# Will this change to a Trainium2 kernel pass its check?

The kernel runs 3 model parts in a row (unet, mamba780, pythia1b) on the 8 cores of one Trainium2 chip. It is written with Tile and Bass and kept as a source tree under src/, which a build step joins into one file. The check builds it, runs it in the instruction-level simulator with the race detector on, and compares the outputs with a reference. The source before the change passes.

## The change

~~~diff
--- a/src/common/stream.py
+++ b/src/common/stream.py
@@ -2,12 +2,11 @@
 TURN = 48
 def ring(k, i):
     return k.sem(f"w{i % RING}")
-def issue(k, first, loads, queue=None):
-    queue = queue or k.sp
+def issue(k, first, loads):
     for i, parts in enumerate(loads, first):
         assert len(parts) == 3
         if i >= RING:
-            queue.wait_ge(ring(k, i), TURN * (i // RING))
+            k.sp.wait_ge(ring(k, i), TURN * (i // RING))
         for dst, src in parts:
-            queue.dma_start(out=dst, in_=src).then_inc(ring(k, i), 16)
+            k.sp.dma_start(out=dst, in_=src).then_inc(ring(k, i), 16)
 
--- a/src/mamba/output.py
+++ b/src/mamba/output.py
@@ -4,7 +4,7 @@
 from src.common.stream import RING, TURN, ring
 from src.common.turn import columns, turn
 from src.mamba.config import EPS, INNER, LAST
-from src.unet.plan import L_WO
+from src.mamba.plan import L_O
 def residual_rows(k, bank_a, bank_b):
     s, a = k.sb, k.act
     wide, fold, x = bank_a[:].bitcast(BF), bank_b[:].bitcast(BF), s["xrow"]
@@ -33,7 +33,7 @@
     by_pool(k, out).then_inc(pool, 1)
 def partial24(k, bank):
     s, pe, a, p = k.sb, k.pe, k.act, k.pool
-    pe.wait_ge(ring(k, L_WO), TURN * (L_WO // RING + 1))
+    pe.wait_ge(ring(k, L_O), TURN * (L_O // RING + 1))
     pe.wait_ge(k.sem("mg.t"), 1)
     for m in range(3):
         for n in range(3):
--- a/src/mamba/plan.py
+++ b/src/mamba/plan.py
@@ -29,8 +29,8 @@
     ("rs", (P, 3), F32), ("rs24", (24, 1), F32), ("pickx", (P, 80), F32)])
 PLAN += pack("UG", 12288, [("pb2", (P, CH), BF)])
 FIRST = UNET_LOADS
-L_Z, L_ZX, L_U, L_UX, L_BC, L_BCX, L_KP = range(FIRST, FIRST + 7)
-LOADS = FIRST + 7
+L_Z, L_ZX, L_U, L_UX, L_BC, L_BCX, L_KP, L_O = range(FIRST, FIRST + 8)
+LOADS = FIRST + 8
 def _rows(dst, src):
     by = src.rearrange("(r q) n -> r q n", q=160)
     return [(dst[:, 0:8], src.rearrange("(r q) n -> q r n", q=160)[0:128])] + [(dst[:, 8 + h], by[:, 128 + h : 160 : 2]) for h in range(2)]
--- a/src/schedule.py
+++ b/src/schedule.py
@@ -26,8 +26,6 @@
     conv.block2(k)
     after_gather(k, 1)
     stream.issue(k, unet.L_QS, weights[unet.L_QS :])
-    k.act.wait_ge(arrival(k, 1, "B"), 16)
-    stream.issue(k, unet.L_WO, mamba.output_loads(k), k.act)
     warm(k, 20, k.ps[0])
     conv.convolve2(k)
     conv.block3(k)
@@ -45,6 +43,8 @@
     prep.repeats(k)
     k.pe.wait_ge(k.sem("un.h"), 8)
     warm(k, 14, k.ps[5])
+    after_gather(k, 3)
+    stream.issue(k, mamba.L_O, mamba.output_loads(k))
     output.project(k)
     p_prep.columns(k, k.ps[5])
     p_prep.keys(k, (k.ps[0], k.ps[1]), k.ps[7])
--- a/src/unet/plan.py
+++ b/src/unet/plan.py
@@ -54,8 +54,8 @@
     ("ptc", (P, 4, 512), BF, "MA", 12288),
     ("yT", (P, CHUNKS, 384), BF, "YT", 0),
 ]
-L_C1, L_C2, L_Q, L_QS, L_K, L_KS, L_V, L_VS, L_O, L_WO = 0, 3, 6, 7, 8, 9, 10, 11, 12, 13
-LOADS = 14
+L_C1, L_C2, L_Q, L_QS, L_K, L_KS, L_V, L_VS, L_O = 0, 3, 6, 7, 8, 9, 10, 11, 12
+LOADS = 13
 def _rows(dst, src):
     by = src.rearrange("(r q) n -> r q n", q=160)
     return [(dst[:, 0:8], src.rearrange("(r q) n -> q r n", q=160)[0:128])] + [(dst[:, 8 + h], by[:, 128 + h : 160 : 2]) for h in range(2)]
@@ -72,6 +72,6 @@
     last = w["o"].rearrange("(k q) n -> k q n", q=320)[:, 128:192].rearrange("k (x h) n -> k x (h n)", h=2)
     wo = s["wo"]
     out.append([(wo[:, 0:8:2], by[0:128]), (wo[:, 1:8:2], by[192:320]), (wo[:, 8:10].rearrange("p h n -> p (h n)"), last)])
-    assert len(out) == LOADS - 1
+    assert len(out) == LOADS
     return out
 
~~~

## Review

The change moves the output weight load from the act queue after arrival 1 B to the sp queue after gather 3, and renumbers the ring slots. What order of calls does src/schedule.py set around both places, and what does after_gather wait for?

~~~text
$ cat -n src/schedule.py | sed -n '1,80p'
1	from src.common import arena, stream
2	from src.common.exchange import GAIN, PIECES, arrival, on_rank0_wait, sends_done
3	from src.common.kernel import BF
4	from src.common.warm import warm
5	from src.common.tables import EXP, GELU, SILU, SQRT, load_table
6	from src.mamba import conv as m_conv, decay, gate, norm, output as m_output, plan as mamba, prep, proj, rows, ssd
7	from src.pythia import attention as p_attention, ffn, norm as p_norm, output as p_output, plan as pythia, prep as p_prep, qkv as p_qkv
8	from src.unet import attention, conv, load, output, plan as unet
9	def after_gather(k, n):
10	    k.sp.wait_ge(arrival(k, n, "B"), 16 * (n // 2 + 1))
11	def unet_layer(k):
12	    load.dmas(k)
13	    weights = unet.loads(k)
14	    stream.issue(k, 0, weights[0 : unet.L_C2])
15	    load.turn(k)
16	    prep.columns_begin(k)
17	    prep.masks(k)
18	    conv.block1(k)
19	    load.late_dmas(k)
20	    k.act.wait_ge(arrival(k, 0, "B"), 16)
21	    prep.dmas(k)
22	    warm(k, 22, k.ps[7])
23	    conv.convolve1(k)
24	    after_gather(k, 0)
25	    stream.issue(k, unet.L_C2, weights[unet.L_C2 : unet.L_QS])
26	    conv.block2(k)
27	    after_gather(k, 1)
28	    stream.issue(k, unet.L_QS, weights[unet.L_QS :])
29	    k.act.wait_ge(arrival(k, 1, "B"), 16)
30	    stream.issue(k, unet.L_WO, mamba.output_loads(k), k.act)
31	    warm(k, 20, k.ps[0])
32	    conv.convolve2(k)
33	    conv.block3(k)
34	    after_gather(k, 2)
35	    stream.issue(k, mamba.L_Z, mamba.loads(k))
36	    stream.issue(k, pythia.L_KP, pythia.early(k))
37	    k.pool.wait_ge(arrival(k, 2, "B"), 32)
38	    mamba.dt_loads(k)
39	    prep.columns(k, k.ps[7])
40	    prep.diagonals(k)
41	    warm(k, 18, k.ps[5])
42	    attention.run(k, p_prep.dmas)
43	    conv.send(k, 3, "gB", 256)
44	    prep.gains(k)
45	    prep.repeats(k)
46	    k.pe.wait_ge(k.sem("un.h"), 8)
47	    warm(k, 14, k.ps[5])
48	    output.project(k)
49	    p_prep.columns(k, k.ps[5])
50	    p_prep.keys(k, (k.ps[0], k.ps[1]), k.ps[7])
51	def mamba_stream(k, y0):
52	    after_gather(k, 4)
53	    output.own_rows(k, y0)
54	    stream.issue(k, pythia.L_K, pythia.attention(k))
55	    stream.issue(k, pythia.L_UP0, pythia.up(k, 0))
56	    stream.issue(k, pythia.L_UP1, pythia.up(k, 1))
57	def mamba_layer(k, y0):
58	    b = k.ps
59	    k.pe.wait_ge(k.sem("pk.ac"), 6)
60	    output.turn_rows(k)
61	    norm.squares(k)
62	    proj.first(k, (b[3], b[1], b[2]))
63	    proj.dt(k, b[0])
64	    norm.sums(k, b[7])
65	    proj.channels(k, b[4], 512)
66	    decay.steps(k, b[0])
67	    proj.channels(k, b[5], 640)
68	    decay.cumulate(k, b[0])
69	    decay.fades(k, 0, b[7])
70	    norm.spread(k, b[6])
71	    m_conv.pad(k)
72	    decay.fades(k, 1, b[0])
73	    for x in (2, 0, 1, 3, 4):
74	        m_conv.scale(k, x)
75	    decay.fades(k, 2, b[7])
76	    m_conv.taps(k, 0)
77	    decay.fades(k, 3, b[0])
78	    m_conv.taps(k, 1)
79	    decay.fades(k, 4, b[7])
80	    proj.gate(k, b[6], 2, "mn.dv", 2)
~~~

src/schedule.py lines 9-10 show after_gather putting a wait on sp for arrival n B, and line 36 issues pythia.L_KP before the new place of the load at line 47. Which ring slots and which SBUF regions does src/mamba/plan.py give to its loads and to output_loads?

~~~text
$ cat -n src/mamba/plan.py | sed -n '1,80p'
1	from concourse import bass
2	from src.common.arena import pack
3	from src.common.kernel import BF, F32, P
4	from src.mamba.config import BC, CH, CHUNKS, DT, DT_END, EXTRA, LAST, MINE, ROWS, U, WIDTH, Z
5	from src.unet.plan import LOADS as UNET_LOADS
6	KC = CHUNKS + EXTRA
7	PLAN = pack("CONST", 4096, [("tri", (P, 128), F32), ("ones_f", (P, 128), F32), ("mask4", (P, 512), BF), ("mask_f", (P, 512), F32)])
8	PLAN += pack("MW", 0, [("win", (P, KC, WIDTH), BF)])
9	PLAN += pack("CONST", 1632, [("tri_bf", (P, 128), BF), ("dah", (P, 18), BF), ("dal", (P, 18), BF), ("gT24", (P, 3, 32), BF)])
10	PLAN += pack("MO", 0, [("wor", (P, 3, CH), BF)])
11	PLAN += pack("UG", 0, [("rx", (ROWS, 3, CH), BF), ("r24", (96, 2, CH), BF), ("link", (P, 384), BF), ("put2", (P, 2, 128), BF), ("pb", (P, 2, CH), BF),
12	                       ("ssg24", (LAST, 8), F32), ("ssg", (P, 8, 3), F32)])
13	PLAN += pack("UG", 9216, [("yb", (P, 3, 512), BF)])
14	PLAN += pack("UG", 15360, [("p24", (96, 512), BF)])
15	PLAN += pack("MA", 7680, [("rb", (P, 3, CH), BF)])
16	PLAN += pack("UA", 6400, [
17	    ("E", (P, 18, 128), BF), ("vald", (P, 3, MINE), BF), ("vald2", (P, 2, MINE), BF), ("S1", (P, MINE), BF), ("S2", (P, MINE), BF),
18	    ("ysum", (P, 2, MINE), F32)])
19	PLAN += pack("UA", 19456, [("wcol", (P, 10), BF), ("pick", (P, 80), BF)])
20	PLAN += pack("UA", 2560, [("xrow", (LAST, CH), BF), ("xres", (P, 12, LAST), BF)])
21	PLAN += pack("MA", 0, [("sq", (P, CHUNKS, 384), BF)])
22	PLAN += pack("MA", 0, [("sz", (P, 3, MINE), BF), ("mg", (P, 3, MINE), BF), ("gT", (P, 3, 384), BF), ("sqj", (P, MINE), BF)])
23	PLAN += pack("MA", 7680, [("Rb", (P, 384), F32), ("uS", (P, 5, 392), BF), ("valT", (P, 3, 384), BF), ("putT", (P, 384), BF), ("getT", (P, 384), BF)])
24	PLAN += pack("MA", 16992, [
25	    ("dg", (P, 20, 128), BF), ("dskip", (P, 3, 128), BF), ("mvrow", (17, 128), BF), ("trow", (4, 640), BF), ("brow3", (1, 18), BF),
26	    ("gcol", (P, 17), F32), ("tapc", (P, 20), F32), ("b18", (P, 18), F32), ("skc", (P, 3), F32), ("rst", (P, 3), F32),
27	    ("dx", (P, 18), F32), ("dl", (P, 18), F32), ("dt", (P, 18), F32), ("da", (P, 18), F32), ("na", (P, 6), F32), ("nrl", (P, 18), F32),
28	    ("tot", (P, 18), F32), ("er", (P, 18), F32), ("de", (P, 18), F32), ("et", (P, 18), F32), ("ssq", (P, 3), F32),
29	    ("rs", (P, 3), F32), ("rs24", (24, 1), F32), ("pickx", (P, 80), F32)])
30	PLAN += pack("UG", 12288, [("pb2", (P, CH), BF)])
31	FIRST = UNET_LOADS
32	L_Z, L_ZX, L_U, L_UX, L_BC, L_BCX, L_KP = range(FIRST, FIRST + 7)
33	LOADS = FIRST + 7
34	def _rows(dst, src):
35	    by = src.rearrange("(r q) n -> r q n", q=160)
36	    return [(dst[:, 0:8], src.rearrange("(r q) n -> q r n", q=160)[0:128])] + [(dst[:, 8 + h], by[:, 128 + h : 160 : 2]) for h in range(2)]
37	def _extra(dst, src):
38	    last = src[1408:1440].rearrange("(c h) n -> c h n", h=2)
39	    return [(dst[:, 10], src[1280:1408]), (dst[0:96, 11], src[1440:1536]), (dst[0:16, 12:14], last)]
40	def loads(k):
41	    win, w = k.sb["win"], {x: k.ins[f"mamba780_w_{x}"] for x in "zu"}
42	    mine = w["u"][:, bass.ds(k.rank(k.sp) * MINE, MINE)]
43	    out = []
44	    for at, n, src in ((Z, MINE, w["z"]), (U, MINE, mine), (BC, 256, w["u"][:, 3072:3328])):
45	        out += [_rows(win[:, :, at : at + n], src[0:1280]), _extra(win[:, :, at : at + n], src)]
46	    return out
47	def dt_loads(k):
48	    dst, src = k.sb["win"][:, :, DT:DT_END], k.ins["mamba780_w_dt"]
49	    for out, in_ in _rows(dst, src[0:1280]) + _extra(dst, src):
50	        k.pool.dma_start(out=out, in_=in_).then_inc(k.sem("w.dt"), 16)
51	def output_loads(k):
52	    by = k.ins["mamba780_w_o"].rearrange("(m p) n -> p m n", p=128)
53	    return [[(k.sb["wor"][:, m], by[:, m]) for m in range(3)]]
54	def vectors(k):
55	    s, ins = k.sb, {x: k.ins[f"mamba780_{x}"] for x in ("g_a", "taps", "dt_bias", "a_log", "skip", "g_o")}
56	    g, r = ins["g_a"], s["mvrow"]
57	    by = g[0:1280].rearrange("(r q) -> r q", q=160)
58	    out = [(r[0:8, :], by[:, 0:128], False)]
59	    out += [(r[8 + h : 9 + h, :].rearrange("o (r c) -> o r c", r=8), by[:, 128 + h : 160 : 2].unsqueeze(0), True) for h in range(2)]
60	    out += [(r[10:11, :], g[1280:1408].unsqueeze(0), False), (r[11:12, 0:96], g[1440:1536].unsqueeze(0), False)]
61	    out += [(r[12 + h : 13 + h, 0:16], g[1408 + h : 1440 : 2].unsqueeze(0), True) for h in range(2)]
62	    out += [(r[14:17, :], ins["g_o"].rearrange("(m p) -> m p", p=128), False)]
63	    mine = ins["taps"][:, bass.ds(k.rank(k.act) * MINE, MINE)]
64	    out += [(s["trow"][:, 0:384], mine, False), (s["trow"][:, 384:640], ins["taps"][:, 3072:3328], False)]
65	    return out + [(s["brow3"][:, 6 * i : 6 * i + 6], ins[x].unsqueeze(0), False) for i, x in enumerate(("dt_bias", "a_log", "skip"))]
~~~

src/mamba/plan.py lines 31-33 derive the mamba slots from the LOADS of src/unet/plan.py, and MO 0 holds wor. What is RING in src/common/stream.py, and does issue order the writes of one slot by waits?

~~~text
$ cat -n src/common/stream.py | sed -n '1,30p'
1	RING = 8
2	TURN = 48
3	def ring(k, i):
4	    return k.sem(f"w{i % RING}")
5	def issue(k, first, loads, queue=None):
6	    queue = queue or k.sp
7	    for i, parts in enumerate(loads, first):
8	        assert len(parts) == 3
9	        if i >= RING:
10	            queue.wait_ge(ring(k, i), TURN * (i // RING))
11	        for dst, src in parts:
12	            queue.dma_start(out=dst, in_=src).then_inc(ring(k, i), 16)
~~~

src/common/stream.py line 1 sets RING to 8, and lines 9-10 make slot i wait for the full count of the slot eight before it. Hazards to follow are the bytes of wor in MO, the lost act wait on arrival 1 B, the renumbered counts, and sp blocked on gather 3. Where does src/common/arena.py place MO, and which regions overlap it?

~~~text
$ cat -n src/common/arena.py | sed -n '1,80p'
1	from contextlib import contextmanager
2	from src.common.kernel import BF, F32, P
3	BASE, END = 16512, 229344
4	SIZES = dict(CONST=8192, UW=33280, UG=23040, UA=19968, MO=9216, PK=49152, MA=27648, MW=29568, YT=7680, SPARE=4960)
5	START, _at = {}, BASE
6	for _name, _size in SIZES.items():
7	    START[_name] = _at
8	    _at += _size
9	assert _at <= END, _at
10	def pack(region, byte, tensors):
11	    rows = []
12	    for name, shape, dtype in tensors:
13	        size = 2 if dtype == BF else 4
14	        for n in shape[1:]:
15	            size *= n
16	        rows.append((name, shape, dtype, region, byte))
17	        byte += (size + 31) // 32 * 32
18	    assert byte <= SIZES[region], (region, name, byte)
19	    return rows
20	def place(k, plan):
21	    for name, shape, dtype, region, byte in plan:
22	        k.sb[name] = k.nc.alloc_sbuf_tensor_at(name, list(shape), dtype, offset=START[region] + byte)
23	def banks(k):
24	    for i in range(8):
25	        k.ps[i] = k.nc.alloc_psum_tensor(f"bank{i}", [P, 512], F32)
26	@contextmanager
27	def section(k, name, dram=(), engines=("pe", "act", "dve", "pool", "sp")):
28	    k.sb.touched, k.ps.touched, done = frozenset(), frozenset(), {}
29	    with k.tc.tile_critical(name=name, done=done):
30	        yield
31	        tiles = [t[:] for t in (*(k.sb[n] for n in sorted(k.sb.touched)), *(k.ps[i] for i in sorted(k.ps.touched)), *dram)]
32	        for e in engines:
33	            fin = k.sem(f"{name}.{e}")
34	            getattr(k, e).nop().then_inc(fin, 1)
35	            done[(fin, 1)] = tiles
~~~

src/common/arena.py lines 4-8 lay MO out as a region of 9216 bytes between UA and PK, so overlap with wor comes only from tensors packed in MO or from offsets past a region's end. Which tensors does src/ place in MO, and who uses wor?

~~~text
$ grep -rnE '"MO"|"wor"|"PK"|"UW"|START\[|alloc_sbuf' src
src/mamba/output.py:40:            mm = pe.matmul(bank[32 * n : 32 * n + 32, :], s["gT24"][:, m], s["wor"][:, m, 512 * n : 512 * n + 512], start=(m == 0), stop=(m == 2),
src/mamba/rows.py:23:        mm = pe.matmul(bank[:], s["gT"][:, m, 128 * i : 128 * i + 128], s["wor"][:, m, 512 * n : 512 * n + 512], start=(m == 0), stop=(m == 2))
src/mamba/plan.py:10:PLAN += pack("MO", 0, [("wor", (P, 3, CH), BF)])
src/mamba/plan.py:53:    return [[(k.sb["wor"][:, m], by[:, m]) for m in range(3)]]
src/pythia/plan.py:5:PLAN = pack("PK", 0, [("kT", (P, 2, TOK, 128), BF), ("pwq", (P, CHUNKS, HEAD), BF), ("pwk", (P, CHUNKS, HEAD), BF), ("pwv", (P, CHUNKS, HEAD), BF),
src/pythia/plan.py:8:PLAN += pack("UW", 0, [("wup", (P, CHUNKS, 128 * UP), BF)])
src/common/arena.py:7:    START[_name] = _at
src/common/arena.py:22:        k.sb[name] = k.nc.alloc_sbuf_tensor_at(name, list(shape), dtype, offset=START[region] + byte)
src/unet/plan.py:10:    ("wc1", (P, CHUNKS, 3, MINE), BF, "UW", 0),
src/unet/plan.py:11:    ("wc2", (P, CHUNKS, 3, MINE), BF, "UW", 9600),
src/unet/plan.py:12:    ("wq", (P, CHUNKS, 192), BF, "UW", 19200),
src/unet/plan.py:13:    ("wk", (P, CHUNKS, 192), BF, "UW", 23040),
src/unet/plan.py:14:    ("wv", (P, CHUNKS, MINE), BF, "UW", 26880),
src/unet/plan.py:15:    ("wo", (P, CHUNKS, MINE), BF, "UW", 30080),
~~~

MO holds wor alone, and two matmuls read it, src/mamba/output.py line 40 and src/mamba/rows.py line 23, so overlap from tensors packed in MO is closed. Which waits in src/ name a ring slot, a TURN multiple or a LOADS constant, and which of them still count on the old numbers?

~~~text
$ grep -rnE 'ring\(|stream\.issue|L_WO|LOADS|TURN|\.sem\(f?"w[0-9{]|RING' src
src/mamba/output.py:4:from src.common.stream import RING, TURN, ring
src/mamba/output.py:7:from src.unet.plan import L_WO
src/mamba/output.py:36:    pe.wait_ge(ring(k, L_WO), TURN * (L_WO // RING + 1))
src/mamba/plan.py:5:from src.unet.plan import LOADS as UNET_LOADS
src/mamba/plan.py:31:FIRST = UNET_LOADS
src/mamba/plan.py:33:LOADS = FIRST + 7
src/mamba/prep.py:3:from src.common.stream import RING, TURN, ring
src/mamba/prep.py:60:        v.wait_ge(ring(k, i), TURN * (i // RING + 1))
src/pythia/output.py:3:from src.common.stream import RING, TURN, ring
src/pythia/output.py:16:    pe.wait_ge(ring(k, L_PO), TURN * (L_PO // RING + 1))
src/pythia/output.py:22:        pe.wait_ge(ring(k, load), TURN * (load // RING + 1))
src/pythia/plan.py:3:from src.mamba.plan import L_KP, LOADS as MAMBA_LOADS
src/pythia/plan.py:20:L_K, L_Q, L_V, L_VP, L_UP0, L_UP1, L_PO, L_DN0, L_DN1 = range(MAMBA_LOADS, MAMBA_LOADS + 9)
src/pythia/attention.py:2:from src.common.stream import RING, TURN, ring
src/pythia/attention.py:50:    pe.wait_ge(ring(k, L_VP), TURN * (L_VP // RING + 1))
src/pythia/ffn.py:2:from src.common.stream import RING, TURN, ring
src/pythia/ffn.py:9:        pe.wait_ge(ring(k, load), TURN * (load // RING + 1))
src/pythia/qkv.py:2:from src.common.stream import RING, TURN, ring
src/pythia/qkv.py:10:    pe.wait_ge(ring(k, load), TURN * (load // RING + 1))
src/pythia/prep.py:2:from src.common.stream import RING, TURN, ring
src/pythia/prep.py:32:    pe.wait_ge(ring(k, L_KP), TURN * (L_KP // RING + 1))
src/schedule.py:14:    stream.issue(k, 0, weights[0 : unet.L_C2])
src/schedule.py:25:    stream.issue(k, unet.L_C2, weights[unet.L_C2 : unet.L_QS])
src/schedule.py:28:    stream.issue(k, unet.L_QS, weights[unet.L_QS :])
src/schedule.py:30:    stream.issue(k, unet.L_WO, mamba.output_loads(k), k.act)
src/schedule.py:35:    stream.issue(k, mamba.L_Z, mamba.loads(k))
src/schedule.py:36:    stream.issue(k, pythia.L_KP, pythia.early(k))
src/schedule.py:54:    stream.issue(k, pythia.L_K, pythia.attention(k))
src/schedule.py:55:    stream.issue(k, pythia.L_UP0, pythia.up(k, 0))
src/schedule.py:56:    stream.issue(k, pythia.L_UP1, pythia.up(k, 1))
src/schedule.py:127:    stream.issue(k, pythia.L_PO, pythia.last(k))
src/common/stream.py:1:RING = 8
src/common/stream.py:2:TURN = 48
src/common/stream.py:3:def ring(k, i):
src/common/stream.py:4:    return k.sem(f"w{i % RING}")
src/common/stream.py:9:        if i >= RING:
src/common/stream.py:10:            queue.wait_ge(ring(k, i), TURN * (i // RING))
src/common/stream.py:12:            queue.dma_start(out=dst, in_=src).then_inc(ring(k, i), 16)
src/unet/output.py:5:from src.common.stream import RING, TURN, ring
src/unet/output.py:10:    k.pe.wait_ge(ring(k, L_O), TURN * (L_O // RING + 1))
(55 lines in all)
~~~

In the 40 of 55 lines printed, ring waits use the constants, pythia starts at MAMBA_LOADS in src/pythia/plan.py line 20, and src/mamba/output.py line 36 waits for the output load. How does src/common/exchange.py define arrival, who increments it, and on which queue does it send?

~~~text
$ cat -n src/common/exchange.py | sed -n '1,80p'
1	from concourse.replica_groups import get_cc_xor_peer_info
2	from src.common.kernel import CORES
3	PIECES = 64
4	def to_all(k, dst, src, pattern, arrived, local, **sizes):
5	    return k.pool.remote_dma_broadcast_einops(dst, src, remote_sem=arrived, local_sem=local, repeat=pattern, sizes=sizes or None)
6	def deal(k, dst, src, pattern, arrived, local):
7	    return k.pool.remote_dma_broadcast_einops(dst, src, remote_sem=arrived, local_sem=local, rearrange=pattern)
8	def arrival(k, n, piece):
9	    return k.sem(f"ag{n % 2}{piece}")
10	def gather160(k, n, buf, col, wide, fold, cut, sem, value):
11	    width = wide.shape[1]
12	    js = width // 128
13	    local = k.sem("agl")
14	    def straight(piece, a, b):
15	        to_all(k, buf[:, 0:8, col + a : col + b], wide[:, a:b], "R p t -> S p R t", arrival(k, n, piece), local)
16	    k.pool.wait_ge(sem, value - 1)
17	    straight("A", 0, cut)
18	    k.pool.wait_ge(sem, value)
19	    for h in range(2):
20	        to_all(k, buf[:, 8 + h, col : col + width], fold[h : 32 * js : 2, :], "R (j c) t -> S (R c) (j t)", arrival(k, n, "F"), local, j=js)
21	    straight("B", cut, width)
22	def engines(rank):
23	    mask = get_cc_xor_peer_info(rank, rank).peer_dma_mask
24	    return [e for e in range(16) if mask >> e & 1]
25	GAIN = sum(len(engines(r)) for r in range(1, CORES))
26	def to_rank0(k, moves, sem):
27	    for arm in k.pool.switch_core_id(n=128):
28	        r = arm.logical % CORES
29	        if r == 0:
30	            k.pool.nop()
31	            continue
32	        peer = get_cc_xor_peer_info(arm.logical, r)
33	        assert peer.peer_dma_mask == sum(1 << e for e in engines(r))
34	        todo = moves(r)
35	        for i, (dst, src) in enumerate(todo):
36	            mask = sum(1 << e for e in engines(r)[i :: len(todo)])
37	            k.pool.remote_dma(dst, src, k.sem(sem), k.sem("p2p"), peer.peer_pid, peer.peer_routing_id, mask)
38	def on_rank0_wait(k, sem, value):
39	    for arm in k.pool.switch_core_id(n=128):
40	        if arm.logical % CORES == 0:
41	            k.pool.wait_ge(k.sem(sem), value)
42	        else:
43	            k.pool.nop()
44	def sends_done(k, calls):
45	    for arm in k.pool.switch_core_id(n=128):
46	        r = arm.logical % CORES
47	        if r:
48	            k.pool.wait_ge(k.sem("p2p"), calls * len(engines(r)))
49	        else:
50	            k.pool.nop()
~~~

src/common/exchange.py lines 8-21 show arrivals 1 and 3 sharing ag1B, with pool sending pieces A, F and B after a wait on sem. The act wait on arrival 1 B, src/schedule.py line 29, goes away. What do block2, convolve2, block3 and send in src/unet/conv.py put on act, and which waits guard the gathered tiles?

~~~text
$ cat -n src/unet/conv.py | sed -n '1,80p'
1	from src.common.exchange import PIECES, arrival, gather160
2	from src.common.groupnorm import DVE_STEPS, combine, moments, moments_both
3	from src.common.kernel import ACT, ALU, BF
4	from src.common.stream import RING, TURN, ring
5	from src.unet.config import B1, B2, BA, CHUNKS, COL, CUT, G1, G2, GA, S1, S2, ZERO
6	from src.unet import load
7	from src.unet.plan import L_C1, L_C2
8	def convolve(k, c, w, first, g, wide, fold, between=None):
9	    pe, cv = k.pe, k.sem("un.cv")
10	    def taps(chunks, a, b, begin, end):
11	        for j in range(3):
12	            i = first + j
13	            pe.wait_ge(ring(k, i), TURN * (i // RING + 1))
14	            for ch in chunks:
15	                at = COL - 1 + j
16	                mm = pe.matmul(wide[:, a:b], w[:, ch, j, 0:128], g[:, ch, at + a : at + b], start=(begin and j + ch == 0),
17	                               stop=(end and j == 2 and ch == 7), skip_group_check=True)
18	        return mm
19	    pe.wait_ge(arrival(k, c, "A"), 16)
20	    taps(range(8), 0, 256, True, False)
21	    pe.wait_ge(arrival(k, c, "F"), 32)
22	    taps((8, 9), 0, 512, False, False)
23	    pe.wait_ge(arrival(k, c, "B"), 16)
24	    taps(range(8), 256, 512, False, True).then_inc(cv, 1)
25	    if between:
26	        between(k)
27	    for j in range(3):
28	        for ch in range(CHUNKS):
29	            for q in range(4):
30	                at = COL - 1 + j + 128 * q
31	                mm = pe.matmul(fold[32 * q : 32 * q + 32, 0:128], w[:, ch, j, 128:160], g[:, ch, at : at + 128],
32	                               start=(j + ch == 0), stop=(j * CHUNKS + ch == 29), tile_position=(0, 32 * q))
33	    mm.then_inc(cv, 1)
34	def activate(k, n, src0, src1, func):
35	    s, a, h = k.sb, k.act, k.sem("un.h")
36	    if n:
37	        a.wait_ge(k.sem("agl"), PIECES * n)
38	    a.wait_ge(k.sem("gn.dv"), DVE_STEPS * n + 19)
39	    a.activation(s["h0"][:], src0, func, bias=s["gn_bi"][:, 0:1], scale=s["gn_sc"][:, 0:1]).then_inc(h, 1)
40	    a.wait_ge(k.sem("gn.dv"), DVE_STEPS * n + 20)
41	    a.activation(s["h1"][:], src1, func, bias=s["gn_bi"][:, 1:2], scale=s["gn_sc"][:, 1:2]).then_inc(h, 1)
42	def send(k, n, buf, cut):
43	    gather160(k, n, k.sb[buf], COL, k.sb["h0"][:], k.sb["h1"], cut, k.sem("un.h"), 2 * n + 2)
44	def block1(k):
45	    s, vec, v, a = k.sb, k.sb["vec"], k.dve, k.act
46	    wide, fold = k.ps[0][:].bitcast(BF)[:, 0:512], k.ps[1][:].bitcast(BF)[:, 0:128]
47	    v.wait_ge(k.sem("in.pe"), 1)
48	    k.pe.wait_ge(k.sem("in.grp"), 1)
49	    moments_both(k, 0, wide, fold)
50	    load.first_vectors(k)
51	    combine(k, 0, vec[:, G1], vec[:, B1], vec[:, ZERO])
52	    a.wait_ge(k.sem("gn.dv"), 2)
53	    a.copy(s["x0"][:], wide)
54	    a.copy(s["x1"][:], fold)
55	    activate(k, 0, wide, fold, ACT.Silu)
56	    send(k, 0, "gA", CUT)
57	def convolve1(k):
58	    convolve(k, 0, k.sb["wc1"], L_C1, k.sb["gA"], k.ps[4], k.ps[5], load.vectors)
59	def block2(k):
60	    vec, v, cv = k.sb["vec"], k.dve, k.sem("un.cv")
61	    wide, fold = k.ps[4][:], k.ps[5][:, 0:128]
62	    v.wait_ge(k.sem("in.dv"), 9)
63	    for a, src in enumerate((wide, fold)):
64	        v.wait_ge(cv, 1 + a)
65	        moments(k, 1, a, src, vec[:, S1])
66	    combine(k, 1, vec[:, G2], vec[:, B2], vec[:, S1])
67	    activate(k, 1, wide, fold, ACT.Silu)
68	    send(k, 1, "gB", CUT)
69	def convolve2(k):
70	    convolve(k, 1, k.sb["wc2"], L_C2, k.sb["gB"], k.ps[2], k.ps[3])
71	def block3(k):
72	    s, vec, v, cv, dv = k.sb, k.sb["vec"], k.dve, k.sem("un.cv"), k.sem("un.res")
73	    v.wait_ge(k.sem("un.h"), 2)
74	    for a, (out, bank, x) in enumerate((("xn0", k.ps[2][:], "x0"), ("xn1", k.ps[3][:, 0:128], "x1"))):
75	        v.wait_ge(cv, 3 + a)
76	        v.scalar_tensor_tensor(s[out][:], bank, vec[:, S2, a : a + 1], s[x][:], ALU.add, ALU.add).then_inc(dv, 1)
77	        v.wait_ge(dv, 1 + a)
78	        moments(k, 2, a, s[out][:], vec[:, ZERO])
79	    combine(k, 2, vec[:, GA], vec[:, BA], vec[:, ZERO])
80	    activate(k, 2, s["xn0"][:], s["xn1"][:], ACT.Identity)
~~~

In src/unet/conv.py lines 34-41 and 71-80 act in block3 waits for agl and for gn.dv counts that follow un.cv, and un.cv follows arrival 1 on pe at lines 19-24. In src/schedule.py after line 80, do the rows.py matmuls on wor come before or after partial24?

~~~text
$ cat -n src/schedule.py | sed -n '80,150p'
80	    proj.gate(k, b[6], 2, "mn.dv", 2)
81	    gate.copy_z(k, 2, b[6])
82	    k.pool.wait_ge(k.sem("mj.pe"), 6)
83	    rows.residual(k)
84	    output.send_rows(k, y0)
85	    rows.repeat(k)
86	    for x in (2, 3, 4):
87	        m_conv.taps(k, x)
88	    load_table(k, SILU)
89	    for x in range(5):
90	        m_conv.activate(k, x)
91	    ssd.link(k, b[7])
92	    proj.gate(k, b[6], 1, "mg.z", 1)
93	    gate.copy_z(k, 1, b[6])
94	    ssd.turn(k)
95	    ssd.values(k)
96	    k.pe.wait_ge(k.sem("mf.ac"), 16)
97	    proj.gate(k, b[6], 0, "mg.z", 2)
98	    gate.copy_z(k, 0, b[6])
99	    gate.silu(k, 2)
100	    k.pe.wait_ge(k.sem("mf.ac"), 18)
101	    ssd.states(k, b[7], b[0])
102	    for c in (1, 0):
103	        gate.silu(k, c)
104	    ssd.inside(k, 2, b[4])
105	    ssd.carried(k, 2, b[7])
106	    gate.gate(k, 2, b[4])
107	    ssd.inside(k, 1, b[5])
108	    ssd.carried_pe(k, 1, b[0])
109	    ssd.inside(k, 0, b[3])
110	    gate.turn(k, 2, b[6])
111	    ssd.carried_dve(k, 1, b[0])
112	    m_output.partial24(k, b[7])
113	    k.pe.wait_ge(k.sem("mg.t"), 2)
114	    k.pe.wait_ge(k.sem("ms.dv"), 13)
115	    m_output.residual_rows(k, b[4], b[6])
116	    m_output.residual_turn(k, b[0])
117	    for c, bank, out in ((1, b[5], b[1]), (0, b[3], b[2])):
118	        gate.gate(k, c, bank)
119	        gate.turn(k, c, out)
120	    rows.squares_send(k)
121	    p_prep.gains(k)
122	def pythia_layer(k):
123	    b = k.ps
124	    load_table(k, SQRT)
125	    k.sp.wait_ge(k.sem("mo.xp"), 1)
126	    k.sp.wait_ge(k.sem("mg.r24"), 64)
127	    stream.issue(k, pythia.L_PO, pythia.last(k))
128	    m_output.sum24(k, b[6], b[7])
129	    rows.partial_pe(k, 0, b[3])
130	    p_norm.mean(k, b[7])
131	    p_norm.variance(k, b[7])
132	    rows.partial_pe(k, 1, b[4])
133	    load_table(k, EXP)
134	    p_norm.affine(k, 0, "ha")
135	    p_norm.affine(k, 1, "hm")
136	    p_output.begin(k)
137	    for i, bank in enumerate((b[7], b[0], b[1])):
138	        p_qkv.project(k, i, bank)
139	    p_qkv.finish(k, (b[7], b[0], b[1]), b[2])
140	    p_attention.scores(k, b[2], b[0])
141	    p_attention.softmax(k, b[0])
142	    ffn.up(k, b[6], range(0, 4))
143	    rows.partial_pe(k, 2, b[5])
144	    k.pe.wait_ge(k.sem("pq.dv"), 4)
145	    p_attention.turn(k, b[1], b[2])
146	    p_attention.mix(k, b[7])
147	    ffn.up(k, b[6], range(4, 8))
148	    load_table(k, GELU)
149	    m_output.squares_scale(k)
150	    rows.partial_send(k, 0, (b[3], b[4], b[5]))
~~~

src/schedule.py line 112 puts partial24, which waits for the load, before the partial_pe calls at lines 129, 132 and 143, so on pe the wor reads follow one wait. The new sp wait on gather 3 stands inside unet_layer. What does src/unet/output.py wait for on pe before it reads the tiles of gather 3, and what is on sp there?

~~~text
$ cat -n src/unet/output.py | sed -n '1,50p'
1	from src.common.exchange import gather160, to_rank0
2	from src.common.kernel import ALU, BF
3	from src.common.project import folded, pieces
4	from src.common.turn import columns, turn
5	from src.common.stream import RING, TURN, ring
6	from src.unet.config import BO, COL, MINE
7	from src.unet.plan import L_O
8	def project(k):
9	    v, s, o, y, g, w, vec = k.dve, k.sb, k.sem("un.o"), k.sem("un.y"), k.sb["gB"], k.sb["wo"], k.sb["vec"]
10	    k.pe.wait_ge(ring(k, L_O), TURN * (L_O // RING + 1))
11	    pieces(k, 3, 32, 256, 512, [(k.ps[2], lambda ch: w[:, ch, 0:128], lambda ch, a, b: g[:, ch, COL + a : COL + b], o)])
12	    folded(k, k.ps[3], lambda ch: w[:, ch, 128:160], lambda ch, j: g[:, ch, COL + 128 * j : COL + 128 * j + 128], o)
13	    v.wait_ge(o, 1)
14	    v.scalar_tensor_tensor(s["x0"][:], k.ps[2][:], vec[:, BO, 0:1], s["xn0"][:], ALU.add, ALU.add).then_inc(y, 1)
15	    v.wait_ge(o, 2)
16	    v.scalar_tensor_tensor(s["x1"][:], k.ps[3][:, 0:128], vec[:, BO, 1:2], s["xn1"][:], ALU.add, ALU.add).then_inc(y, 1)
17	    gather160(k, 4, s["yT"], 0, s["x0"][:, 0:384], s["x1"], 256, y, 2)
18	def turn_rows(k):
19	    pe, v, s, o, y = k.pe, k.dve, k.sb, k.sem("un.o"), k.sem("un.y")
20	    bank = k.ps[0][:].bitcast(BF)
21	    pe.wait_ge(y, 2)
22	    turn(k, zip(columns(bank, 5), [*columns(s["x0"][:], 4), s["x1"][:]])).then_inc(o, 1)
23	    v.wait_ge(o, 3)
24	    v.tensor_copy(s["xt"][:, :, 0:128], bank[:, 0:512].rearrange("p (i c) -> p i c", i=4)).then_inc(y, 1)
25	    v.tensor_copy(s["xt"][:, :, 128:160], bank[:, 512:640].rearrange("p (j c) -> p j c", j=4)).then_inc(y, 1)
26	def rows_view(dram):
27	    return dram.rearrange("(i p) c -> p i c", p=128)
28	def own_rows(k, dram):
29	    k.sp.wait_ge(k.sem("un.y"), 4)
30	    k.sp.dma_start(out=rows_view(dram)[:, :, 0:MINE], in_=k.sb["xt"][:]).then_inc(k.sem("un.own"), 16)
31	def send_rows(k, dram):
32	    k.pool.wait_ge(k.sem("un.y"), 4)
33	    to_rank0(k, lambda r: [(rows_view(dram)[:, :, MINE * r : MINE * r + MINE], k.sb["xt"][:])], "un.rows")
~~~

src/unet/output.py line 11 passes gather 3 with base count 32 to pieces, and lines 29-30 put an sp wait in own_rows, called from mamba_stream. What counts does src/common/project.py wait for on the pieces of gather 3?

~~~text
$ cat -n src/common/project.py | sed -n '1,40p'
1	from src.common.exchange import arrival
2	ALL = range(10)
3	def pieces(k, n, value, cut, width, products):
4	    def part(product, chunks, a, b, first, last):
5	        bank, lhs, rhs, done = product
6	        for ch in chunks:
7	            mm = k.pe.matmul(bank[:, a:b], lhs(ch), rhs(ch, a, b), start=(first and ch == 0), stop=(last and ch == 7), skip_group_check=True)
8	        if last and done is not None:
9	            mm.then_inc(done, 1)
10	    k.pe.wait_ge(arrival(k, n, "A"), value)
11	    for p in products:
12	        part(p, range(8), 0, cut, True, False)
13	    k.pe.wait_ge(arrival(k, n, "F"), 2 * value)
14	    for p in products:
15	        part(p, (8, 9), 0, width, False, False)
16	    k.pe.wait_ge(arrival(k, n, "B"), value)
17	    for p in products:
18	        part(p, range(8), cut, width, False, True)
19	def whole(k, bank, lhs, rhs, done):
20	    for ch in ALL:
21	        mm = k.pe.matmul(bank, lhs(ch), rhs(ch), start=(ch == 0), stop=(ch == 9))
22	    mm.then_inc(done, 1)
23	def folded(k, bank, lhs, rhs, done):
24	    for ch in ALL:
25	        for j in range(4):
26	            mm = k.pe.matmul(bank[32 * j : 32 * j + 32, 0:128], lhs(ch), rhs(ch, j), start=(ch == 0), stop=(ch == 9), tile_position=(0, 32 * j))
27	    mm.then_inc(done, 1)
~~~

src/common/project.py line 16 has pe wait for the same ag1B count of 32. Which sp instructions stand anywhere in src/, so that the queue ahead of and behind the new wait on gather 3 is complete?

~~~text
$ grep -rnE 'k\.sp\b|\bsp\.|nc\.sync' src
src/mamba/rows.py:58:    k.sp.wait_ge(k.sem("mr.y"), j + 1)
src/mamba/rows.py:60:        k.sp.dma_start(out=dst, in_=src).then_inc(k.sem("mo.own"), 16)
src/mamba/plan.py:42:    mine = w["u"][:, bass.ds(k.rank(k.sp) * MINE, MINE)]
src/schedule.py:10:    k.sp.wait_ge(arrival(k, n, "B"), 16 * (n // 2 + 1))
src/schedule.py:125:    k.sp.wait_ge(k.sem("mo.xp"), 1)
src/schedule.py:126:    k.sp.wait_ge(k.sem("mg.r24"), 64)
src/schedule.py:154:    k.sp.wait_ge(k.sem("un.own"), 16)
src/schedule.py:172:    k.sp.wait_ge(k.sem("mo.own"), 16 * 9)
src/schedule.py:180:    with k.tc.If(k.rank(k.sp) == 0):
src/schedule.py:181:        k.nc.sync.dma_start(out=k.outs[i], in_=dram[:, :])
src/schedule.py:199:    k.nc.sync.dma_start(out=k.outs[2], in_=k.sb["y2row"][:])
src/common/stream.py:6:    queue = queue or k.sp
src/common/kernel.py:18:        self.pe, self.act, self.dve, self.pool, self.sp = nc.tensor, nc.scalar, nc.vector, nc.gpsimd, nc.sync
src/unet/output.py:29:    k.sp.wait_ge(k.sem("un.y"), 4)
src/unet/output.py:30:    k.sp.dma_start(out=rows_view(dram)[:, :, 0:MINE], in_=k.sb["xt"][:]).then_inc(k.sem("un.own"), 16)
src/unet/plan.py:64:    odd = k.rank(k.sp) % 2
src/unet/load.py:13:    k.sp.dma_start(out=s["xt"][:], in_=ins["unet_x"].rearrange("(i p) c -> p i c", p=128)).then_inc(ld, 16)
src/unet/load.py:14:    k.sp.dma_start(out=s["groups_f"][:], in_=table[:, 128:640]).then_inc(k.sem("in.g"), 16)
~~~

src/pythia/prep.py line 32 waits by the constant, and the sp grep over src/ shows nothing printed that gather 3 needs behind the new wait. src/mamba/output.py line 36 follows the renumbered slot.

## Verdict

1. The wor load moves from act, slot 13, to sp, slot 20, behind gather 3; the six mamba weight loads and L_KP move down one slot. LOADS stays 13 + 8 = 21, so pythia's slots stay.
2. Bytes: MO (arena.py line 7) holds wor alone in the grep. partial24 waits for w4 at 48 * (20 // 8 + 1) = 144, after slots 4, 12 and 20; partial_pe follows on pe (schedule.py lines 112, 129).
3. Counts: stream.py line 10 holds slot 20 until w4 reaches 96, which needs slots 4 and 12. The pe wait for slot 12 at 96 (unet/output.py line 10) therefore cannot be met early. Mamba prep.py line 60 and pythia prep.py line 32 use the constants.
4. Lost act wait: convolve2 puts nothing on act; block3's activate waits for gn.dv at DVE_STEPS * 2 + 19, which follows un.cv and arrival 1 on pe (conv.py lines 23, 38, 75).
5. Gather 3: sp waits for ag1B at 32, the count pe takes in project.py line 16. Its send (schedule.py line 43) precedes the wait, and the sp grep shows no earlier need for a later sp instruction, so no cycle.
6. The heaviest risk is the shared w4 count, closed in step 3. The detector's own rules were not read; that remains open with small weight. The kernel likely passes.

Forecast: passes.

## The check

~~~text
tile_stack_unet_mamba780_pythia1b.py: 39 modules, 1823 lines
Relative error of output 0 in the simulator: 2.764e-03
Relative error of output 1 in the simulator: 4.701e-03
Relative error of output 2 in the simulator: 5.452e-03
1 passed
~~~

## What the pass rests on

The check passed with all three outputs within tolerance. The wait in partial24 on slot L_O appears to carry the ordering of the wor load before its pe reads. Which files of lib/concourse define RaceCondition and SemaphoreRace?

~~~text
$ grep -rnE 'RaceCondition|SemaphoreRace|race_detect' lib/concourse
(library or docs, not printed)
~~~

After the passing change, what lines in src/mamba/output.py hold the wait on slot L_O?

~~~text
$ cat -n src/mamba/output.py | sed -n '32,44p'
32	    k.pool.wait_ge(dv, value)
33	    by_pool(k, out).then_inc(pool, 1)
34	def partial24(k, bank):
35	    s, pe, a, p = k.sb, k.pe, k.act, k.pool
36	    pe.wait_ge(ring(k, L_O), TURN * (L_O // RING + 1))
37	    pe.wait_ge(k.sem("mg.t"), 1)
38	    for m in range(3):
39	        for n in range(3):
40	            mm = pe.matmul(bank[32 * n : 32 * n + 32, :], s["gT24"][:, m], s["wor"][:, m, 512 * n : 512 * n + 512], start=(m == 0), stop=(m == 2),
41	                           tile_position=(0, 32 * n))
42	    mm.then_inc(k.sem("mo.pe24"), 1)
43	    a.wait_ge(k.sem("mo.pe24"), 1)
44	    a.copy(s["p24"][:], bank[0:96, :]).then_inc(k.sem("mo.p24"), 1)
~~~

lib/concourse/race_detector.pyi line 42 makes SemaphoreRace a kind of RaceCondition, and src/mamba/output.py line 36 now holds the wait on L_O. The hit at race_detector.pyi line 141 speaks of completion of descriptors. What does that part say about a read of bytes that a DMA wrote without a wait for its semaphore?

~~~text
$ cat -n lib/concourse/race_detector.pyi | sed -n '85,164p'
(library or docs, not printed)
~~~

The lines read in race_detector.pyi did not state how an unwaited read is treated. src/mamba/output.py line 36 is the wait seen before the wor reads. Does the check report a race between the wor load and partial24 without it?

The wait for slot L_O at src/mamba/output.py line 36 makes pe wait for w4 to reach 144, the end of the three wor loads that sp now issues after gather 3. The nops that end the unet section in src/common/arena.py lines 32-35 show issue, not completion, and no later sp load is waited for by pe in the lines read before partial24. Without the wait, the matmul reads of wor should be unordered with the DMA writes, even if the bytes arrive long before; RaceCondition is likely.

~~~diff
--- a/src/mamba/output.py
+++ b/src/mamba/output.py
@@ -33,7 +33,6 @@
     by_pool(k, out).then_inc(pool, 1)
 def partial24(k, bank):
     s, pe, a, p = k.sb, k.pe, k.act, k.pool
-    pe.wait_ge(ring(k, L_O), TURN * (L_O // RING + 1))
     pe.wait_ge(k.sem("mg.t"), 1)
     for m in range(3):
         for n in range(3):
~~~

The build should succeed and the race detector likely stops the run with RaceCondition on wor, between a DMA write issued by sp and a pe matmul in partial24 at src/mamba/output.py line 40.

~~~text
tile_stack_unet_mamba780_pythia1b.py: 39 modules, 1822 lines
E   concourse.bass_interp.WorkerRaceCondition: Worker process crashed during simulation: 1 (exit code 1), 2 (exit code 1), 3 (exit code 1), 4 (exit code 1), 5 (exit code 1), 6 (exit code 1), 7 (exit code 1), 8 (exit code 1)
E   Worker 1 raised bass_rust.RaceCondition: Single-core race (core 0)
E   READ(timed_kernel/wor_154) without proper synchronization with prior op WRITE(timed_kernel/wor_154) that updates w4 to 112, but this READ only waited on w4 >= 96. The prior op is SDMA packets on HWDGE queue of SP (qSPDynamicHW) engines 0,1,2,3,4,5,6,7,8,9,10,11,12,13,14,15 (#62 on engine 0).
E   Prior Instruction I-1477 :  SP DMACopy wait:S[w4]>=96 out=[dt.bfloat16@timed_kernel/wor_154_set:[[4608, 128], [1, 1536]]] in=[dt.bfloat16@mamba780_w_o_set:[[1536, 128], [1, 1536]]] queue=qSPDynamicHW mode=Copy oob_is_err=True cce_op=AluOpType.bypass single_packet=False ant_dge_precooked=True  update:S[w4]+=16 layer=timed_kernel
E   Current Instruction I-2430 :  PE Matmult wait:S[mg_t]>=1 out=[dt.float32@bank7_set:[[512, 32], [1, 512]]] in=[dt.bfloat16@timed_kernel/wor_154_set:[[4608, 128], [1, 512]], dt.bfloat16@timed_kernel/gT24_153_set:[[96, 128], [1, 32]]] start_tensor_calc=True stop_tensor_calc=False tile_size=(128, 32) tile_position=(0, 0)  layer=timed_kernel
E   Prior WRITE AP: PhysicalAccessPattern(ap=[[4608, 128], [1, 1536]], offset=0, dtype=dt.bfloat16, dynamic_ap_info=None, memref='timed_kernel/wor_154', memsetref='timed_kernel/wor_154_set', shape_register=None, bass_ap=None)
E   Current READ AP: PhysicalAccessPattern(ap=[[4608, 128], [1, 512]], offset=0, dtype=dt.bfloat16, dynamic_ap_info=None, memref='timed_kernel/wor_154', memsetref='timed_kernel/wor_154_set', shape_register=None, bass_ap=None)
E   Shadow view of prior WRITE:1167
E   Shadow view of current READ:1685
E   Prior Instruction Traceback:
E     File "test_sim_stack_unet_mamba780_pythia1b.py", line 1161, in test_tile_stack_unet_mamba780_pythia1b
E       _rtest()
E     File "test_sim_stack_unet_mamba780_pythia1b.py", line 867, in test_tile_stack_unet_mamba780_pythia1b
E       _ret = tile_stack_unet_mamba780_pythia1b_kernel(tc, ins, outs)
E     File "src/main.py:9, in tile_stack_unet_mamba780_pythia1b_kernel
E       schedule__run(common_kernel__Kernel(tc, ins, outs))
E     File "src/schedule.py:190, in schedule__run
E       schedule__unet_layer(k)
E     File "src/schedule.py:47, in schedule__unet_layer
E       common_stream__issue(k, mamba_plan__L_O, mamba_plan__output_loads(k))
E     File "src/common/stream.py:11, in common_stream__issue
E       k.sp.dma_start(out=dst, in_=src).then_inc(common_stream__ring(k, i), 16)
E   Current Instruction Traceback:
E     File "test_sim_stack_unet_mamba780_pythia1b.py", line 1161, in test_tile_stack_unet_mamba780_pythia1b
E       _rtest()
E     File "test_sim_stack_unet_mamba780_pythia1b.py", line 867, in test_tile_stack_unet_mamba780_pythia1b
E       _ret = tile_stack_unet_mamba780_pythia1b_kernel(tc, ins, outs)
E     File "src/main.py:9, in tile_stack_unet_mamba780_pythia1b_kernel
E       schedule__run(common_kernel__Kernel(tc, ins, outs))
E     File "src/schedule.py:193, in schedule__run
E       schedule__mamba_layer(k, y0)
E     File "src/schedule.py:112, in schedule__mamba_layer
E       mamba_output__partial24(k, b[7])
E     File "src/mamba/output.py:39, in mamba_output__partial24
E       mm = pe.matmul(bank[32 * n : 32 * n + 32, :], s["gT24"][:, m], s["wor"][:, m, 512 * n : 512 * n + 512], start=(m == 0), stop=(m == 2),
E   caused by RuntimeError: in instruction I-2430: OpDebugInfo(OpDebugInfoData { op_name: None, tensorizer_id: None, filename: Some("tile_stack_unet_mamba780_pythia1b.py"), lineno: Some(541), bass_funcname: Some("mamba_output__partial24"), kernel_name: Some("test_tile_stack_unet_mamba780_pythia1b:timed_kernel"), 
E   (The other workers' errors are in this exception's `raised`, and on stderr.)
1 failed
~~~

## Why

The change moves the load of wor from act's queue on w5 to sp's queue on w4, slot 20, and the wait at src/mamba/output.py line 36 now names that slot: in partial24, pe waits for w4 to reach 144, the sum of 48 each from slots 4, 12 and 20, before its matmuls read wor. The changed kernel passed. With that line deleted, worker 1 raised RaceCondition: the matmul's read of wor had waited only for w4 >= 96, while the prior sp DMA write updates w4 to 112. The runs do not isolate the removed act wait or the added sp wait for gather 3. In the source before and in the version that passed, the wait in partial24 took its semaphore and count from its load's slot; deleting it from the latter brought the race.

Read before the verdict: src/schedule.py:1-80, src/mamba/plan.py:1-80, src/common/stream.py:1-30, src/common/arena.py:1-80, src/common/exchange.py:1-80, src/unet/conv.py:1-80, src/schedule.py:80-150, src/unet/output.py:1-50, src/common/project.py:1-40.
